# Will this change to a Trainium2 kernel pass its check?

The kernel runs 3 model parts in a row (loftr, citri, dsdec) on the 8 cores of one Trainium2 chip. It is written with Tile and Bass and kept as a source tree under src/, which a build step joins into one file. The check builds it, runs it in the instruction-level simulator with the race detector on, and compares the outputs with a reference. The source before the change passes.

## The change

~~~diff
--- a/src/citri/pair.py
+++ b/src/citri/pair.py
@@ -3,12 +3,12 @@
 HALF = 16
 def norm(k):
     with solo(k, "pair", k.a.h3[:], k.a.h3p[:]):
-        exchange.to_partner(k, ((k.mark.h3, 1),), k.a.h3p[:], k.a.h3[:], k.pair.h3, k.pair.credit)
+        exchange.to_partner(k, ((k.mark.h3, 1),), k.a.h3p[:], k.a.h3[:], k.pair.h3, k.pair.credit, dbg=k.dbg[0])
         k.nc.gpsimd.nop().then_inc(k.mark.pair, 1)
     k.tc.no_sync_barrier()
 def parts(k, n):
     with solo(k, "parts", k.a.psend[:], k.a.precv[:]):
-        exchange.to_partner(k, ((k.pair.credit, HALF), (k.act, n.act)), k.a.precv[:], k.a.psend[:], k.pair.parts)
+        exchange.to_partner(k, ((k.pair.credit, HALF), (k.act, n.act)), k.a.precv[:], k.a.psend[:], k.pair.parts, dbg=k.dbg[1])
         k.nc.gpsimd.nop().then_inc(k.mark.parts, 1)
     k.tc.no_sync_barrier()
 
--- a/src/common/exchange.py
+++ b/src/common/exchange.py
@@ -1,4 +1,4 @@
-from src.common.cores import CHIP_ARMS, engines, target
+from src.common.cores import BY_CORE, CHIP_ARMS, engines, target
 EVERY = [list(range(8))]
 def broadcast(tc, *moves, before=None):
     with tc.collective(replica_groups=EVERY, shared_outs=[dst for dst, _, _ in moves], sems=len(moves)) as cc:
@@ -9,7 +9,7 @@
             cc.wait_inc(recv, inc, acquire=[dst])
         return cc.last_trigger
 GATHER = dict(repeat="R p f -> S p R f")
-def to_partner(k, ready, dst, src, there, credit=None):
+def to_partner(k, ready, dst, src, there, credit=None, dbg=None):
     pool = k.nc.gpsimd
     for arm in pool.switch_core_id(n=CHIP_ARMS):
         other = target(arm, arm.logical % 8 ^ 1)
@@ -19,4 +19,9 @@
         pool.remote_dma(dst, src, remote_sem=there, local_sem=k.sent.pair, **other)
         if credit:
             pool.remote_sem_update(remote_sem=credit, local_sem=k.sent.pair, **other)
+        rank = arm.logical % 8
+        if rank:
+            pool.remote_sem_update(remote_sem=dbg[rank], local_sem=k.dbgs, **target(arm, 0))
+            for i in range(1, 8):
+                pool.nop().then_inc(dbg[i], engines(BY_CORE[i]))
 
--- a/src/common/kernel.py
+++ b/src/common/kernel.py
@@ -21,6 +21,8 @@
         self.small, self.fin, self.mark = sems("small", SMALL), sems("fin", SECTIONS), sems("mark", MARKS)
         self.far, self.sent, self.own = sems("far", ROWS, fresh=True), sems("sent", ROWS + " pair"), sems("own", "y0 y1")
         self.pair = sems("pair", "credit h3 parts", fresh=True)
+        self.dbg = [[tc.alloc_semaphore(f"dbg{j}_{i}", fresh=True) for i in range(8)] for j in range(2)]
+        self.dbgs = tc.alloc_semaphore("dbgs")
         self.y0 = tc.nc.dram_tensor("y0_every", [1280, 512], BF)
         self.y1 = tc.nc.dram_tensor("y1_every", [1024, 1024], BF)
 
--- a/src/schedule.py
+++ b/src/schedule.py
@@ -4,6 +4,7 @@
 from src.citri import out as out2
 from src.citri import plan as plan2
 from src.common import consts, rows, stream
+from src.common.cores import BY_CORE, engines
 from src.common.kernel import START
 from src.common.sections import close, section, solo
 from src.dsdec import cache, context, final, latent, scores, vectors, weights
@@ -82,6 +83,9 @@
     with section(k, "pair", "0123", plan2.PAIR, ("gate", 3, "e2s hid2 wup wgate", "4567")):
         stream.behind(k, 2)
         load3.latent(k)
+        for i in range(1, 8):
+            k.nc.sync.wait_ge(k.dbg[0][i], engines(BY_CORE[i]))
+            k.nc.sync.nop()
         n = vectors.pad(k, n, k.a.wgate)
         n = cache.keys(k, n, 4)
         n = cache.latents(k, n, 5, ((6, 7, 0),))
@@ -100,6 +104,9 @@
     with section(k, "gate", "01234567", plan3.GATE, ("kvs", 1, "kvs"), ("qs", 2, "qs"), ("y1r", 1, "y1r")):
         stream.behind(k, 3)
         stream.run(k, plan3.WUV, load3.third(k))
+        for i in range(1, 8):
+            k.nc.sync.wait_ge(k.dbg[1][i], engines(BY_CORE[i]))
+            k.nc.sync.nop()
         n = down.own(k, n, range(6))
         n = gate.excite(k, n)
         n = w = down.own(k, n, range(6, 8))
~~~

## Review

The diff adds per-rank debug semaphores dbg0 and dbg1, increments in to_partner, and waits on nc.sync in the pair and gate sections of src/schedule.py. What surrounds these two hunks: which sections, calls and engine work stand before the new waits?

~~~text
$ cat -n src/schedule.py | sed -n '60,135p'
60	        n = query.mix(k, n)
61	        n = o = oproj.run(k, n)
62	        n = mlp.norm(k, n, *between(k, 3, (3, 4, 0, 0)))
63	        n = mlp.up(k, n)
64	        n = vectors.turn(k, n)
65	        n = mlp.down(k, n)
66	        stream.run(k, plan1.WMUP, load.weights(k, "w_mup", "w_mdown"))
67	        stream.run(k, plan2.WUP, load2.second(k, o.pe))
68	        down.bias(k)
69	        n, ready = conv.edges(k, n)
70	        n = conv.run(k, n, ready, lambda n: out.copy(k, out.turn(k, n), n.pe + 1, k.mark.y0r))
71	        c = n.pe
72	        n = vectors.blank(k, n)
73	        n = norm2.run(k, n, c, *between(k, 4, (4, 5, 0, 0)))
74	        k.nc.vector.wait_ge(k.dve, n.dve)
75	        k.nc.vector.nop().then_inc(k.mark.h3, 1)
76	        n = u = up.run(k, n, True)
77	        stream.run(k, plan3.WQ, load3.second(k, c))
78	        close(k, n, "dense")
79	    k.tc.no_sync_barrier()
80	    return n, [u.act - 3 + b for b in range(4)]
81	def half(k, n, free):
82	    with section(k, "pair", "0123", plan2.PAIR, ("gate", 3, "e2s hid2 wup wgate", "4567")):
83	        stream.behind(k, 2)
84	        load3.latent(k)
85	        n = vectors.pad(k, n, k.a.wgate)
86	        n = cache.keys(k, n, 4)
87	        n = cache.latents(k, n, 5, ((6, 7, 0),))
88	        before = n.act
89	        n = up.run(k, n, False, free, down.rows(k, n, before))
90	        n = n._replace(pe=n.pe + 1)
91	        n = gate.sums(k, n, k.mark.gate)
92	        m, act = n, n.act
93	        n = down.partial(k, n, range(1), act)
94	        n = gate.squeeze(k, n, k.mark.gate)
95	        n = down.partial(k, n, range(1, 8), act)
96	        close(k, n, "pair")
97	    return n
98	def third(k, n):
99	    a = k.a
100	    with section(k, "gate", "01234567", plan3.GATE, ("kvs", 1, "kvs"), ("qs", 2, "qs"), ("y1r", 1, "y1r")):
101	        stream.behind(k, 3)
102	        stream.run(k, plan3.WUV, load3.third(k))
103	        n = down.own(k, n, range(6))
104	        n = gate.excite(k, n)
105	        n = w = down.own(k, n, range(6, 8))
106	        n = gate.forward(k, n)
107	        n = f = query3.norm(k, n)
108	        n = h = down.scaled(k, n, w.pe)
109	        n = query3.project(k, n, f, k.mark.kvs)
110	        n = query3.absorb(k, n, k.mark.qs)
111	        k.nc.tensor.wait_ge(k.mark.qs, 2)
112	        n = g = down.gated(k, n, h.act)
113	        n = cache.rotary(k, n, (1, 2, 3))
114	        n = out2.turn(k, n, g.dve, k.mark.y1r)
115	        close(k, n, "gate")
116	    return n
117	def fourth(k, n):
118	    with section(k, "attend", "0123456", plan3.ATTEND, ("mixs", 1, "mixs")):
119	        stream.behind(k, 4)
120	        stream.run(k, plan3.WO, load3.fourth(k))
121	        n = p = scores.pack(k, n)
122	        n = final.blank(k, n)
123	        n = vectors.pad(k, n, k.a.wupg)
124	        k.nc.tensor.wait_ge(k.act, p.act)
125	        k.nc.tensor.wait_ge(k.dve, p.dve)
126	        n = u = scores.past(k, n, 0, range(5))
127	        n = latent.norm(k, n)
128	        n = scores.past(k, n, 1, range(2))
129	        n = m = weights.maximum(k, n._replace(dve=n.dve), 0, u.pe)
130	        n = r = latent.rotary(k, n, m.dve - 3)
131	        n = e = weights.powers(k, n, 0, m.dve)
132	        n = scores.new(k, n, r.dve)
133	        n = v = scores.past(k, n, 1, range(2, 5))
134	        n = q = weights.late(k, n, 0, n.dve)
135	        n = x = weights.maximum(k, n, 1, v.pe)
~~~

The lines show the pair section beginning with stream.behind(k, 2) and load3.latent(k), and the gate section with stream.behind(k, 3); they do not show where pair.norm and pair.parts are called. The diff uses BY_CORE, CHIP_ARMS, engines and target: what do they hold, and what count does engines(BY_CORE[i]) give?

~~~text
$ cat -n src/common/cores.py | sed -n '1,60p'
1	from concourse.libnrt import ArmIdentity
2	from concourse.replica_groups import get_dma_mask_from_physical
3	CHIP_ARMS = 128
4	ARMS = [ArmIdentity(k, n=CHIP_ARMS) for k in range(CHIP_ARMS)]
5	BY_CORE = {arm.logical: arm for arm in ARMS}
6	def target(arm, rank):
7	    pa = BY_CORE[arm.logical - arm.logical % 8 + rank].pa
8	    return dict(pid=pa.pnc, routing_id=pa.rid, dma_engine_mask=get_dma_mask_from_physical(arm.pa.phys, pa.phys))
9	def engines(arm, rank=0):
10	    return bin(target(arm, rank)["dma_engine_mask"]).count("1")
11	def arrivals(count):
12	    (total,) = {sum(engines(BY_CORE[c + r]) for r in range(1, 8)) for c in range(0, CHIP_ARMS, 8)}
13	    return total * count
~~~

engines counts the bits of the DMA mask from a core to a rank, by default rank 0, and target names the rank as destination, so the waited count is the mask's bit count. How does to_partner order its waits, transfer and credit on gpsimd, and where is local_sem k.sent.pair waited or counted in this file?

~~~text
$ cat -n src/common/exchange.py | sed -n '1,40p'
1	from src.common.cores import CHIP_ARMS, engines, target
2	EVERY = [list(range(8))]
3	def broadcast(tc, *moves, before=None):
4	    with tc.collective(replica_groups=EVERY, shared_outs=[dst for dst, _, _ in moves], sems=len(moves)) as cc:
5	        if before:
6	            before()
7	        incs = [cc.remote_dma_broadcast_einops(dst, src, remote_sem=recv, **pattern) for (dst, src, pattern), recv in zip(moves, cc.sems)]
8	        for (dst, _, _), recv, inc in zip(moves, cc.sems, incs):
9	            cc.wait_inc(recv, inc, acquire=[dst])
10	        return cc.last_trigger
11	GATHER = dict(repeat="R p f -> S p R f")
12	def to_partner(k, ready, dst, src, there, credit=None):
13	    pool = k.nc.gpsimd
14	    for arm in pool.switch_core_id(n=CHIP_ARMS):
15	        other = target(arm, arm.logical % 8 ^ 1)
16	        assert engines(arm, arm.logical % 8 ^ 1) == 16
17	        for sem, value in ready:
18	            pool.wait_ge(sem, value)
19	        pool.remote_dma(dst, src, remote_sem=there, local_sem=k.sent.pair, **other)
20	        if credit:
21	            pool.remote_sem_update(remote_sem=credit, local_sem=k.sent.pair, **other)
~~~

The diff passes dbg through pair.norm and pair.parts, which target the gpsimd queue inside solo sections, and adds waits on sync. Where in src do the calls of norm and parts, the gpsimd uses, the sync uses, solo, and remote_dma or remote_sem_update stand?

~~~text
$ grep -rnE 'pair\.(norm|parts)|gpsimd|nc\.sync|solo\(|remote_|k\.sent|mark\.pair|mark\.parts' src
src/citri/down.py:10:    k.nc.gpsimd.memset(a.pat[:, 0:6], 1.0).then_inc(k.pool, 1)
src/citri/down.py:11:    k.nc.gpsimd.memset(a.pat[:, 6:7], 128.0).then_inc(k.pool, 1)
src/citri/down.py:12:    k.nc.gpsimd.memset(a.pat[:, 7:14], 0.0).then_inc(k.pool, 1)
src/citri/down.py:15:    k.nc.sync.dma_start(out=k.a.brow[0:1, 0:2, :].rearrange("o i c -> o (i c)"), in_=k.ins["citri_b_down0"].rearrange("(o c) -> o c", o=1)).then_inc(k.small.bdown, 16)
src/citri/down.py:62:    nc.vector.wait_ge(k.pair.parts, HALF)
src/citri/gate.py:11:    nc.gpsimd.wait_ge(k.pool, n.pool)
src/citri/gate.py:12:    nc.gpsimd.tensor_copy(a.e2s[:, X].rearrange("p (b c) -> p b c", b=4), a.y0o[:, :, NEXT]).then_inc(mark, 1)
src/citri/conv.py:8:        k.nc.gpsimd.affine_select(out=k.a.diag[:, b], in_=spread(taps, 2, 128), compare_op=OP.is_equal, fill=0.0, base=0,
src/citri/conv.py:14:    for engine, sem, h, (first, m, e) in ((nc.gpsimd, k.pool, 0, early), (nc.gpsimd, k.pool, 0, late), (nc.vector, k.dve, 1, early), (nc.gpsimd, k.pool, 1, late)):
src/citri/conv.py:20:        nc.gpsimd.tensor_copy(a.y0o[:, :, at:at + m], a.y0c[:, :, first:first + m]).then_inc(k.pool, 1)
src/citri/load.py:8:    consts.rows(k.nc.sync, k.small.taps, k.a.vr2, [k.ins["citri_taps0"]])
src/citri/load.py:9:    consts.rows(k.nc.sync, k.small.citri, k.a.vr2b, [k.ins["citri_" + v] for v in ("g_a0", "b_a0", "b_up0", "b_down0", "b_sq0", "b_ex0", "ls0")])
src/citri/pair.py:5:    with solo(k, "pair", k.a.h3[:], k.a.h3p[:]):
src/citri/pair.py:7:        k.nc.gpsimd.nop().then_inc(k.mark.pair, 1)
src/citri/pair.py:10:    with solo(k, "parts", k.a.psend[:], k.a.precv[:]):
src/citri/pair.py:11:        exchange.to_partner(k, ((k.pair.credit, HALF), (k.act, n.act)), k.a.precv[:], k.a.psend[:], k.pair.parts)
src/citri/pair.py:12:        k.nc.gpsimd.nop().then_inc(k.mark.parts, 1)
src/schedule.py:153:    with solo(k, "rows0", k.y0[:, :], a.y0r[:]):
src/schedule.py:154:        rows.send(k, out.places(k, k.y0), k.far.y0, k.sent.y0)
src/schedule.py:155:        k.nc.gpsimd.nop().then_inc(k.mark.rows0, 1)
src/schedule.py:157:    pair.norm(k)
src/schedule.py:162:    pair.parts(k, n)
src/schedule.py:167:    with solo(k, "rows1", k.y1[:, :], a.y1r[:]):
src/schedule.py:168:        rows.send(k, out2.places(k, k.y1), k.far.y1, k.sent.y1)
src/schedule.py:169:        k.nc.gpsimd.nop().then_inc(k.mark.rows1, 1)
src/schedule.py:171:    with solo(k, "y0", k.y0[:, :], a.y0r[:]):
src/schedule.py:176:    with solo(k, "y1", k.y1[:, :], a.y1r[:]):
src/schedule.py:199:        k.nc.gpsimd.wait_ge(k.sent.pair, 48)
src/schedule.py:204:        (k.nc.sync if q % 2 else k.nc.scalar).dma_start(out=k.outs[2][:, q * 512:q * 512 + 512], in_=k.a.y2r[q][:])
src/common/sections.py:5:def solo(k, mark, *tensors):
src/common/sections.py:8:    for engine, sem, count in ((k.nc.tensor, k.pe, n.pe), (k.nc.scalar, k.act, n.act), (k.nc.vector, k.dve, n.dve), (k.nc.gpsimd, k.pool, n.pool)):
src/common/stream.py:3:    sp = k.nc.sync
src/common/stream.py:16:    k.nc.gpsimd.nop().then_inc(k.go, 1)
src/common/stream.py:19:    k.nc.sync.wait_ge(k.go, i)
src/common/rows.py:5:        k.nc.sync.dma_start(out=dst, in_=src).then_inc(own, 16)
src/common/rows.py:7:    pool = k.nc.gpsimd
src/common/rows.py:14:                pool.remote_dma(dst, src, remote_sem=far, local_sem=sent, **target(arm, 0))
src/common/rows.py:19:    sp = k.nc.sync
src/common/rows.py:25:    store = k.nc.sync.dma_start(out=out, in_=every, cond=k.nc.sync.partition_id() == 0, max_dma_last_dim=512)
src/common/consts.py:14:    nc.gpsimd.memset(a.ident[:], 0.0).then_inc(k.pool, 1)
(58 lines in all)
~~~

The exchange.py lines show wait_ge, remote_dma and, with a credit, remote_sem_update on gpsimd per arm, and no wait on k.sent.pair; src/schedule.py:199 waits on k.sent.pair at 48, while the diff's remote update uses k.dbgs as local_sem. What do schedule lines 136 to 210 show of the solo calls around pair.norm and pair.parts, and of the end-of-kernel waits?

~~~text
$ cat -n src/schedule.py | sed -n '136,210p'
136	        n = f = weights.factors(k, n, 0, q.act)
137	        n = weights.powers(k, n, 1, x.dve)
138	        n = z = weights.late(k, n, 1, x.dve)
139	        n = weights.turn(k, n, 0, f.dve)
140	        n = g = weights.factors(k, n, 1, z.act)
141	        n = weights.turn(k, n, 1, g.dve)
142	        n = context.context(k, n)
143	        n = context.mix(k, n, k.mark.mixs)
144	        consts.warm(k, 3, 24)
145	        close(k, n, "attend")
146	    return n
147	def run(k):
148	    a = k.a
149	    n = first(k)
150	    state.gather(k)
151	    stream.release(k)
152	    n, free = second(k, n)
153	    with solo(k, "rows0", k.y0[:, :], a.y0r[:]):
154	        rows.send(k, out.places(k, k.y0), k.far.y0, k.sent.y0)
155	        k.nc.gpsimd.nop().then_inc(k.mark.rows0, 1)
156	    k.tc.no_sync_barrier()
157	    pair.norm(k)
158	    stream.release(k)
159	    n = half(k, n, free)
160	    gate.gather(k)
161	    stream.release(k)
162	    pair.parts(k, n)
163	    got = []
164	    query3.scatter(k, lambda: got.append(third(k, n)))
165	    (n,) = got
166	    stream.release(k)
167	    with solo(k, "rows1", k.y1[:, :], a.y1r[:]):
168	        rows.send(k, out2.places(k, k.y1), k.far.y1, k.sent.y1)
169	        k.nc.gpsimd.nop().then_inc(k.mark.rows1, 1)
170	    k.tc.no_sync_barrier()
171	    with solo(k, "y0", k.y0[:, :], a.y0r[:]):
172	        rows.keep(k, out.places(k, k.y0), k.own.y0)
173	        rows.landed(k, k.y0, k.far.y0, 3, (k.own.y0, 48), k.mark.y0)
174	    rows.store(k, k.y0[:, :], k.outs[0][:, :])
175	    n = fourth(k, n)
176	    with solo(k, "y1", k.y1[:, :], a.y1r[:]):
177	        rows.keep(k, out2.places(k, k.y1), k.own.y1)
178	        rows.landed(k, k.y1, k.far.y1, 2, (k.own.y1, 32), k.mark.y1)
179	    sent = oproj3.gather_mix(k)
180	    rows.store(k, k.y1[0:512, :], k.outs[1][0:512, :], sent)
181	    with section(k, "project", "34", plan3.PROJECT, ("os", 1, "os")):
182	        n = oproj3.oproj(k, n, k.mark.os)
183	        consts.warm(k, 3, 32)
184	        close(k, n, "project")
185	    oproj3.gather_o(k)
186	    stream.release(k)
187	    with section(k, "mlp", "2356", plan3.MLP, ("hid3", 1, "hid3")):
188	        stream.behind(k, 5)
189	        stream.run(k, plan3.WDOWN, load3.sixth(k))
190	        n = mlp3.norm(k, n)
191	        n = mlp3.gate(k, n, k.mark.hid3)
192	        consts.warm(k, 6, 24)
193	        close(k, n, "mlp")
194	    sent = mlp3.gather_hidden(k)
195	    rows.store(k, k.y1[512:1024, :], k.outs[1][512:1024, :], sent)
196	    with section(k, "final", "01234", plan3.FINAL, *((f"out{q}", 1, f"y2r{q}") for q in range(4))):
197	        n = d = down3.down(k, n)
198	        final.send(k, d)
199	        k.nc.gpsimd.wait_ge(k.sent.pair, 48)
200	        consts.warm(k, 1, 30)
201	        n = final.total(k, n)
202	        close(k, n, "final")
203	    for q in range(4):
204	        (k.nc.sync if q % 2 else k.nc.scalar).dma_start(out=k.outs[2][:, q * 512:q * 512 + 512], in_=k.a.y2r[q][:])
~~~

The grep pointed to src/common/rows.py:7 and 14 as another remote user on gpsimd, called at src/schedule.py:154 and 168 with far and sent semaphores. How does rows.send treat rank 0 and the other ranks, and who waits on far and sent?

~~~text
$ cat -n src/common/rows.py | sed -n '1,40p'
1	from concourse import mybir
2	from src.common.cores import CHIP_ARMS, arrivals, engines, target
3	def keep(k, places, own):
4	    for dst, src in places[0]:
5	        k.nc.sync.dma_start(out=dst, in_=src).then_inc(own, 16)
6	def send(k, places, far, sent, ready=(), ends=()):
7	    pool = k.nc.gpsimd
8	    for arm in pool.switch_core_id(n=CHIP_ARMS):
9	        rank = arm.logical % 8
10	        if rank:
11	            for sem, value in ready:
12	                pool.wait_ge(sem, value)
13	            for dst, src in places[rank]:
14	                pool.remote_dma(dst, src, remote_sem=far, local_sem=sent, **target(arm, 0))
15	            pool.nop().then_inc(far, arrivals(len(places[rank])))
16	            for sem, count in ends:
17	                pool.wait_ge(sem, engines(arm) * count)
18	def landed(k, every, far, count, own, mark):
19	    sp = k.nc.sync
20	    sp.clobber_nop([sp.lower_ap(every[:, :])])
21	    for sem, value in ((far, arrivals(count)), own):
22	        sp.wait_ge(sem, value)
23	    sp.nop().then_inc(mark, 1)
24	def store(k, every, out, send=None):
25	    store = k.nc.sync.dma_start(out=out, in_=every, cond=k.nc.sync.partition_id() == 0, max_dma_last_dim=512)
26	    if send:
27	        order = mybir.DependencyInfo(mybir.DependencyClass.Sync, mybir.DependencyReason.DATA)
28	        k.tc.add_manual_dep(store.ins, send.ins.name, order, reason="behind the send")
29	    k.tc.no_sync_barrier()
~~~

rows.send at lines 6-17 has a similar pattern, with waits added: ranks other than 0 send to rank 0, bump far locally and wait on ends by engines(arm); schedule.py:198-199 then waits k.sent.pair at 48. How does the diff's unwaited k.dbgs compare: where is each sent, fresh, alloc_semaphore and ends named in src?

~~~text
$ grep -rnE 'sent|fresh|alloc_semaphore|ends=|def solo|rows\.send|sem_clear|no_sync_barrier|dbg' src
src/citri/pair.py:8:    k.tc.no_sync_barrier()
src/citri/pair.py:13:    k.tc.no_sync_barrier()
src/schedule.py:79:    k.tc.no_sync_barrier()
src/schedule.py:154:        rows.send(k, out.places(k, k.y0), k.far.y0, k.sent.y0)
src/schedule.py:156:    k.tc.no_sync_barrier()
src/schedule.py:168:        rows.send(k, out2.places(k, k.y1), k.far.y1, k.sent.y1)
src/schedule.py:170:    k.tc.no_sync_barrier()
src/schedule.py:179:    sent = oproj3.gather_mix(k)
src/schedule.py:180:    rows.store(k, k.y1[0:512, :], k.outs[1][0:512, :], sent)
src/schedule.py:194:    sent = mlp3.gather_hidden(k)
src/schedule.py:195:    rows.store(k, k.y1[512:1024, :], k.outs[1][512:1024, :], sent)
src/schedule.py:199:        k.nc.gpsimd.wait_ge(k.sent.pair, 48)
src/common/sections.py:5:def solo(k, mark, *tensors):
src/common/stream.py:15:    k.tc.no_sync_barrier()
src/common/stream.py:17:    k.tc.no_sync_barrier()
src/common/rows.py:6:def send(k, places, far, sent, ready=(), ends=()):
src/common/rows.py:14:                pool.remote_dma(dst, src, remote_sem=far, local_sem=sent, **target(arm, 0))
src/common/rows.py:29:    k.tc.no_sync_barrier()
src/common/exchange.py:19:        pool.remote_dma(dst, src, remote_sem=there, local_sem=k.sent.pair, **other)
src/common/exchange.py:21:            pool.remote_sem_update(remote_sem=credit, local_sem=k.sent.pair, **other)
src/common/kernel.py:15:            return SimpleNamespace(**{n: tc.alloc_semaphore(f"{kind}_{n}", **options) for n in names.split()})
src/common/kernel.py:18:        self.pe, self.act, self.dve, self.pool = (tc.alloc_semaphore(f"at_{n}") for n in Counts._fields)
src/common/kernel.py:19:        self.ring = [tc.alloc_semaphore(f"ring{i}") for i in range(RING)]
src/common/kernel.py:20:        self.go = tc.alloc_semaphore("go")
src/common/kernel.py:22:        self.far, self.sent, self.own = sems("far", ROWS, fresh=True), sems("sent", ROWS + " pair"), sems("own", "y0 y1")
src/common/kernel.py:23:        self.pair = sems("pair", "credit h3 parts", fresh=True)
src/dsdec/final.py:9:    rows.send(k, places, k.far.fs, k.sent.fs, ((k.dve, n.dve),), ((k.sent.y0, 3), (k.sent.y1, 2), (k.sent.fs, 1)))
~~~

The hazards so far are an unwaited local semaphore k.dbgs, seventeen further semaphores, and sync blocked on dbg. How does the library define fresh, and how does it clear semaphores at kernel end?

~~~text
$ grep -rnE 'fresh|def alloc_semaphore|outstanding|sem_clear|clear_sem|sem_range_clear|free_semaphores' lib/concourse
(library or docs, not printed)
~~~

The grep in src showed k.sent.y0, y1 and fs waited through ends in src/dsdec/final.py:9 and k.sent.pair at schedule.py:199; no dbg name is present. The library grep pointed to tile_rust.pyi lines 734 to 749. What does alloc_semaphore promise about clearing at close and about fresh ids?

~~~text
$ cat -n lib/concourse/tile_rust.pyi | sed -n '728,756p'
(library or docs, not printed)
~~~

The two hazards on semaphores are the clear of k.dbgs at context close and the supply of ids. How do the docs state the waits required on local_sem?

~~~text
$ grep -rnE 'local_sem|remote_sem_update|sem(aphore)?s?.*clear|clear.*semaphore|256 semaphores|fresh' docs
(library or docs, not printed)
~~~

By the stub, closing the context clears what alloc_semaphore gave and frees it, unless free_semaphores, called in a critical section, did so before; the docs grep pointed to 02-tile.md:319 and 324. Still open are id supply and sync blocking: what lengths do the name lists have, and on what does the stream wait ahead of dbg?

~~~text
$ grep -rnE 'wait_ge|RING|SMALL|SECTIONS|MARKS|ROWS|def |critical|barrier|then_inc' src/common
src/common/cores.py:6:def target(arm, rank):
src/common/cores.py:9:def engines(arm, rank=0):
src/common/cores.py:11:def arrivals(count):
src/common/arena.py:4:def lay(base, *items):
src/common/arena.py:62:def plan():
src/common/arena.py:64:    def put(mark, base, items, room=None):
src/common/arena.py:90:    def __init__(self, nc):
src/common/arena.py:99:    def pick(self, names, banks=""):
src/common/arena.py:101:    def f32(self, i):
src/common/arena.py:103:    def bf(self, i):
src/common/sections.py:2:def section(k, name, banks, names, *ready):
src/common/sections.py:4:    return k.tc.tile_critical(name=name, done=done)
src/common/sections.py:5:def solo(k, mark, *tensors):
src/common/sections.py:6:    return k.tc.tile_critical(name=mark, done={(getattr(k.mark, mark), 1): list(tensors)})
src/common/sections.py:7:def close(k, n, name):
src/common/sections.py:9:        engine.wait_ge(sem, count)
src/common/sections.py:10:        engine.nop().then_inc(getattr(k.fin, name), 1)
src/common/gemm.py:1:def product(k, out, pieces, start=True, stop=True, shared=False):
src/common/gemm.py:5:            k.nc.tensor.wait_ge(sem, value)
src/common/gemm.py:8:def block(w, i, o, size=128):
src/common/stream.py:1:from src.common.kernel import RING
src/common/stream.py:2:def run(k, first, loads):
src/common/stream.py:5:        if i >= RING:
src/common/stream.py:6:            sp.wait_ge(k.ring[i % RING], 16 * (i // RING))
src/common/stream.py:8:            sp.wait_ge(sem, value)
src/common/stream.py:9:        sp.dma_start(out=out, in_=src).then_inc(k.ring[i % RING], 16)
src/common/stream.py:10:def landed(k, i):
src/common/stream.py:11:    return k.ring[i % RING], 16 * (i // RING + 1)
src/common/stream.py:12:def wait(engine, k, i):
src/common/stream.py:13:    engine.wait_ge(*landed(k, i))
src/common/stream.py:14:def release(k):
src/common/stream.py:15:    k.tc.no_sync_barrier()
src/common/stream.py:16:    k.nc.gpsimd.nop().then_inc(k.go, 1)
src/common/stream.py:17:    k.tc.no_sync_barrier()
src/common/stream.py:18:def behind(k, i):
src/common/stream.py:19:    k.nc.sync.wait_ge(k.go, i)
src/common/rows.py:3:def keep(k, places, own):
src/common/rows.py:5:        k.nc.sync.dma_start(out=dst, in_=src).then_inc(own, 16)
src/common/rows.py:6:def send(k, places, far, sent, ready=(), ends=()):
src/common/rows.py:12:                pool.wait_ge(sem, value)
(122 lines in all)
~~~

The docs grep pointed to 02-tile.md lines 319 and 324: barriers and the end of sends with local_sem, and waits placed ahead of increments. What exactly does that page say of an unwaited local_sem, which is what decides whether k.dbgs may go unwaited?

~~~text
$ cat -n docs/trainium-docs/programming-models/02-tile.md | sed -n '315,328p'
(library or docs, not printed)
~~~

The page says that tc.strict_bb_all_engine_barrier() does not wait until a send that has a local_sem= is finished; the src/common grep shows stream waits on ring and go, and its printed lines give no list lengths, so id supply stays open. Which of the weighed risks does the check report for the changed kernel?

## Verdict

1. The change makes ranks 1 to 7 send a remote_sem_update to rank 0's dbg[rank] after each partner transfer, with local_sem=k.dbgs, and adds sync waits in the pair and gate sections.
2. Count on dbg[i]: rank 0 skips the local bumps, and rank i is its one remote sender; on other ranks a gpsimd nop adds engines(BY_CORE[i]), the value waited for. Each list is waited once. Rank 0's count likely matches the mask bits.
3. Blocking: pair.norm (schedule.py:157) and pair.parts (162) are traced before half and third, each followed by no_sync_barrier (pair.py:8, 13), and the new waits follow stream.behind, load3.latent or stream.run. No cycle was found; the bodies of the loads were not read, so this is likely closed.
4. Seventeen more semaphores are taken; the number of free ids was not read, so this stays open at low weight.
5. Close: by tile_rust.pyi:734-737 closing the context clears what alloc_semaphore gave and frees it, unless free_semaphores, called in a critical section, did so before. The old sends with a local_sem are guarded: final.py:9 passes sent.y0, y1 and fs to the waits at rows.py:16-17, and schedule.py:199 waits sent.pair at 48. The diff adds no wait on k.dbgs, and 02-tile.md:319 says that tc.strict_bb_all_engine_barrier() does not wait until such sends are finished. The senders' increments of dbgs are therefore unordered with its clear. This weighs most: likely a semaphore race.

Forecast: semaphore race.

## The check

~~~text
tile_stack_loftr_citri_dsdec.py: 49 modules, 1649 lines
E   concourse.bass_interp.WorkerRaceCondition: Worker process crashed during simulation: 2 (exit code 1), 3 (exit code 1), 4 (exit code 1), 5 (exit code 1), 6 (exit code 1), 7 (exit code 1), 8 (exit code 1)
E   Worker 2 raised bass_rust.SemaphoreRace: Pool (I-8261) clears semaphore 183:dbgs from 32 to 0 but is not ordered after these increments of it, which may then land after it:
E     Pool (I-2049) (incremented it to 16)
E     Pool (I-3810) (incremented it to 32)
E   (The other workers' errors are in this exception's `raised`, and on stderr.)
1 failed
~~~

## Finding the cause

The check lists workers 2 to 8 as crashed and prints worker 2's semaphore race: Pool clears dbgs from 32 to 0 and is not ordered after two increments. rows.py:16-17 waits on the ends pairs on ranks other than 0. Does src/dsdec/final.py:9 hold the whole list of ends, to which a pair for k.dbgs could be added?

~~~text
$ cat -n src/dsdec/final.py | sed -n '1,30p'
1	from src.common.ops import OP
2	from src.common import rows, transposes
3	from src.common.cores import arrivals
4	def blank(k, n):
5	    k.nc.gpsimd.memset(k.a.fall[:], 0.0).then_inc(k.pool, 1)
6	    return n._replace(pool=n.pool + 1)
7	def send(k, n):
8	    places = [[(k.a.fall[:, r, :], k.a.fs[:])] for r in range(8)]
9	    rows.send(k, places, k.far.fs, k.sent.fs, ((k.dve, n.dve),), ((k.sent.y0, 3), (k.sent.y1, 2), (k.sent.fs, 1)))
10	def total(k, n):
11	    nc, a = k.nc, k.a
12	    o = a.fall[:].rearrange("p r (i t) -> p (r i) t", i=2)
13	    nc.vector.wait_ge(k.dve, n.dve)
14	    nc.vector.tensor_tensor(a.y2T[:, 0:2, :], a.fs[:].rearrange("p (i t) -> p i t", i=2), a.xn[:, 0:2, :], OP.add).then_inc(k.dve, 1)
15	    nc.vector.wait_ge(k.far.fs, arrivals(1))
16	    for q in range(4):
17	        at, end = max(4 * q, 2), 4 * q + 4
18	        nc.vector.tensor_tensor(a.y2T[:, at:end, :], o[:, at:end, :], a.xn[:, at:end, :], OP.add).then_inc(k.dve, 1)
19	    for q in range(4):
20	        nc.tensor.wait_ge(k.dve, n.dve + q + 2)
21	        transposes.turn(k, q, ((a.y2T[:, 4 * q + b, :], b * 128) for b in range(4))).then_inc(k.pe, 1)
22	        engine, copy = ((nc.scalar, nc.scalar.copy), (nc.vector, nc.vector.tensor_copy))[q % 2]
23	        engine.wait_ge(k.pe, n.pe + q + 1)
24	        copy(a.y2r[q][:], a.bf(q)[0:48, 0:512]).then_inc(getattr(k.mark, f"out{q}"), 1)
25	    return n._replace(pe=n.pe + 4, dve=n.dve + 5)
~~~

The same output names worker 2's increments as Pool I-2049, which brings dbgs to 16, and I-3810, which brings it to 32. What do the other workers report in check.log: the same counts, or a different mask width per rank, which the end count engines(arm) must match?

~~~text
$ grep -rnE 'dbgs|SemaphoreRace|incremented it to' check.log
30:bass_rust.SemaphoreRace: Pool (I-8261) clears semaphore 183:dbgs from 16 to 0 but is not ordered after these increments of it, which may then land after it:
46:bass_rust.SemaphoreRace: Pool (I-8261) clears semaphore 183:dbgs from 32 to 0 but is not ordered after these increments of it, which may then land after it:
62:bass_rust.SemaphoreRace: Pool (I-8261) clears semaphore 183:dbgs from 16 to 0 but is not ordered after these increments of it, which may then land after it:
78:bass_rust.SemaphoreRace: Pool (I-8261) clears semaphore 183:dbgs from 16 to 0 but is not ordered after these increments of it, which may then land after it:
94:bass_rust.SemaphoreRace: Pool (I-8261) clears semaphore 183:dbgs from 16 to 0 but is not ordered after these increments of it, which may then land after it:
110:bass_rust.SemaphoreRace: Pool (I-8261) clears semaphore 183:dbgs from 32 to 0 but is not ordered after these increments of it, which may then land after it:
126:bass_rust.SemaphoreRace: Pool (I-8261) clears semaphore 183:dbgs from 32 to 0 but is not ordered after these increments of it, which may then land after it:
143:E   Worker 2 raised bass_rust.SemaphoreRace: Pool (I-8261) clears semaphore 183:dbgs from 32 to 0 but is not ordered after these increments of it, which may then land after it:
144:E     Pool (I-2049) (incremented it to 16)
145:E     Pool (I-3810) (incremented it to 32)
~~~

The message names only the semaphore dbgs among those added. Where in the changed src do dbgs and dbg stand, and does any line wait on k.dbgs?

~~~text
$ grep -rnE dbg src
src/citri/pair.py:6:        exchange.to_partner(k, ((k.mark.h3, 1),), k.a.h3p[:], k.a.h3[:], k.pair.h3, k.pair.credit, dbg=k.dbg[0])
src/citri/pair.py:11:        exchange.to_partner(k, ((k.pair.credit, HALF), (k.act, n.act)), k.a.precv[:], k.a.psend[:], k.pair.parts, dbg=k.dbg[1])
src/schedule.py:87:            k.nc.sync.wait_ge(k.dbg[0][i], engines(BY_CORE[i]))
src/schedule.py:108:            k.nc.sync.wait_ge(k.dbg[1][i], engines(BY_CORE[i]))
src/common/exchange.py:12:def to_partner(k, ready, dst, src, there, credit=None, dbg=None):
src/common/exchange.py:24:            pool.remote_sem_update(remote_sem=dbg[rank], local_sem=k.dbgs, **target(arm, 0))
src/common/exchange.py:26:                pool.nop().then_inc(dbg[i], engines(BY_CORE[i]))
src/common/kernel.py:24:        self.dbg = [[tc.alloc_semaphore(f"dbg{j}_{i}", fresh=True) for i in range(8)] for j in range(2)]
src/common/kernel.py:25:        self.dbgs = tc.alloc_semaphore("dbgs")
~~~

The lines show the ends list complete at src/dsdec/final.py:9 and no wait on k.dbgs in src; check.log gives totals of 16 or 32, and for worker 2 two increments of 16, so the mask width likely differs by rank. Does a wait of engines(arm) times 2 on k.dbgs, through ends, cure the race?

The SemaphoreRace names 183:dbgs: Pool I-8261 clears it from 32 or 16 to 0 and is not ordered after increments of it, on worker 2 two of 16 each. src/common/exchange.py:24, added by the change, makes ranks 1 to 7 use local_sem=k.dbgs once in pair.norm and once in pair.parts. The grep over src shows no wait on k.dbgs, so its end of send may land after the clear at the close of the context. The sends of rows.send to rank 0 are waited by rows.py:16-17 with the pairs in src/dsdec/final.py:9. Each increment likely has the width of the mask from the sending rank to rank 0, and engines(arm) counts the bits of the mask from arm to rank 0, so two sends need engines(arm) times 2.

~~~diff
--- a/src/dsdec/final.py
+++ b/src/dsdec/final.py
@@ -6,7 +6,7 @@
     return n._replace(pool=n.pool + 1)
 def send(k, n):
     places = [[(k.a.fall[:, r, :], k.a.fs[:])] for r in range(8)]
-    rows.send(k, places, k.far.fs, k.sent.fs, ((k.dve, n.dve),), ((k.sent.y0, 3), (k.sent.y1, 2), (k.sent.fs, 1)))
+    rows.send(k, places, k.far.fs, k.sent.fs, ((k.dve, n.dve),), ((k.sent.y0, 3), (k.sent.y1, 2), (k.sent.fs, 1), (k.dbgs, 2)))
 def total(k, n):
     nc, a = k.nc, k.a
     o = a.fall[:].rearrange("p r (i t) -> p (r i) t", i=2)
~~~

The check likely passes: ranks 1 to 7 wait on k.dbgs for both sends before the close clears it, and rank 0, which never sends with dbgs, gets no wait through the rank test at rows.py:10. The early waits on dbg are unchanged.

~~~text
tile_stack_loftr_citri_dsdec.py: 49 modules, 1649 lines
Relative error of output 0 in the simulator: 2.717e-03
Relative error of output 1 in the simulator: 4.004e-03
Relative error of output 2 in the simulator: 4.575e-03
1 passed
~~~

## Why

In src/common/exchange.py the change makes ranks 1 to 7 issue a remote_sem_update to rank 0 in both pair.norm and pair.parts, with k.dbgs as local_sem, and no line of src waited on k.dbgs. The check raised SemaphoreRace: Pool clears dbgs, from 32 or 16 to 0, and is not ordered after increments of it, on worker 2 two of them. The one edit that followed put (k.dbgs, 2) among the ends in src/dsdec/final.py:9, so that Pool on those ranks waits at src/common/rows.py:17 for engines(arm) times 2, and the check passed.

In these runs the kernel failed while dbgs, a local_sem, had no wait for its sends, and held where sent.y0, sent.y1, sent.fs, sent.pair and, where in use, dbgs each had a Pool wait in the final section on the ranks that sent with it.

Read before the verdict: src/schedule.py:60-135, src/common/cores.py:1-60, src/common/exchange.py:1-40, src/schedule.py:136-210, src/common/rows.py:1-40, lib/concourse/tile_rust.pyi:728-756, docs/trainium-docs/programming-models/02-tile.md:315-328.
